# Will this change to a Trainium2 kernel pass its check?

The kernel runs 4 model parts in a row (deberta, fastc, griffin, zamba) on the 8 cores of one Trainium2 chip. It is written with Tile and Bass and kept as a source tree under src/, which a build step joins into one file. The check builds it, runs it in the instruction-level simulator with the race detector on, and compares the outputs with a reference. The source before the change passes.

## The change

~~~diff
--- a/src/common/exchange.py
+++ b/src/common/exchange.py
@@ -1,6 +1,6 @@
 from contextlib import contextmanager
 ALL = [list(range(8))]
-TRANSFERS = 40
+TRANSFERS = 48
 @contextmanager
 def open_exchange(k, landing):
     with k.tc.collective(replica_groups=ALL, shared_outs=[t[:] for t in landing], sems=TRANSFERS) as cc:
@@ -15,6 +15,9 @@
 def receive(k, ticket, hold=False):
     sem, n, dst = ticket
     k.cc.wait_inc(sem, n, acquire=[dst], block_collective=hold)
+def receive_all(k, tickets, hold=False):
+    for ticket in tickets:
+        receive(k, ticket, hold)
 def signal(k, release):
     sem = next_sem(k)
     return sem, k.cc.remote_sem_update_broadcast(sem, release=[t[:] for t in release]).ins.remote_sem_inc()
--- a/src/griffin/gates.py
+++ b/src/griffin/gates.py
@@ -20,12 +20,11 @@
     psum = {("r", 1): ps(0)[0:B, :], ("i", 1): ps(0)[B : 2 * B, :], ("r", 0): ps(1), ("i", 0): ps(2)}
     ready = {("r", 1): p + 1, ("i", 1): p + 1, ("r", 0): p + 2, ("i", 0): p + 3}
     def view(x, tile):
-        return k["g_" + x + "ab"[tile]][0 : SIZES[tile], 0:M]
+        return k[f"g_{x}{t}{'ab'[tile]}"][0 : SIZES[tile], :]
     def tanh_half(kind, tile):
         nc.scalar.wait_ge(k.pe, ready[kind, tile])
         out = view("keep" if kind == "r" else "ti", tile)
         nc.scalar.activation(out=out, in_=psum[kind, tile], func=ACT.Tanh, bias=constant(k, 1 if kind == "r" else 2, tile), scale=0.5).then_inc(k.act, 1)
-    nc.scalar.wait_ge(k.dve, v)
     for i, tile in enumerate((1, 0)):
         at, vt = a + 3 * i, v + 3 * i
         tanh_half("r", tile)
@@ -50,10 +49,11 @@
     p, a, v, g = n
     nc, f = k.nc, slice(t * M, t * M + M)
     for i, tile in enumerate((1, 0)):
-        own = lambda x: k["g_" + x + "ab"[tile]][0 : SIZES[tile], 0:M]
+        own = lambda x: k[f"g_{x}{t}{'ab'[tile]}"][0 : SIZES[tile], :]
         trail, side = (k["g_" + x + "ab"[tile]][0 : SIZES[tile], :] for x in ("trail", "side"))
-        nc.vector.wait_ge(k.act, a - 1 + i)
-        nc.vector.wait_ge(k.dve, v)
+        if t == 0:
+            nc.vector.wait_ge(k.act, a - 1 + i)
+            nc.vector.wait_ge(k.dve, v)
         nc.vector.scalar_tensor_tensor(out=own("ti"), in0=own("ti"), scalar=0.5, in1=own("root"), op0=ALU.mult, op1=ALU.mult).then_inc(k.dve, 1)
         nc.vector.wait_ge(k.dve, v + 3 * i + 1)
         first = trail[:, M - 1 : M] if t else 0.0
--- a/src/griffin/mlp.py
+++ b/src/griffin/mlp.py
@@ -19,8 +19,6 @@
     p, a, v, g = n
     nc, at, rs = k.nc, 2 * m, k[f"g_rs{t}"][:]
     ps = [k.bank(at + j)[:, 0:M] for j in range(2)]
-    if t:
-        nc.tensor.wait_ge(k.dve, v - 6)
     for j, w in enumerate((gate, up)):
         for c in range(8):
             mm = nc.tensor.matmul(ps[j], lhsT=w(ws, c)[:, m * 128 : m * 128 + 128], rhs=k[f"g_x2{t}"][:, c, :], start=c == 0, stop=c == 7)
@@ -38,6 +36,11 @@
     nc.vector.tensor_tensor(out=own, in0=k["g_gate"][:], in1=ps[1], op=ALU.mult).then_inc(k.dve, 1)
     done[(k.dve, v + 3)] = [own]
     return p + 2, a + 1, v + 3, g
+def hidden_all(k, n, t, ws, done):
+    n = row_scales(k, n, t)
+    for m in range(3):
+        n = hidden(k, n, t, m, ws, done)
+    return n
 def down(k, n, t, ws, done):
     p, a, v, g = n
     nc, w, ps = k.nc, part(ws, UD, 4 * FF, 24, 128), k.bank(6 + t)[:, 0:M]
--- a/src/griffin/plan.py
+++ b/src/griffin/plan.py
@@ -11,25 +11,25 @@
     assert top <= LAST, top - WORK
     end = k.place_all(WORK, OWN_TENSORS)
     assert end <= WORK + 31744, end - WORK
+    k.place_all(WORK, MLP_TENSORS)
     k.place("g_x2T1", (128, M), F32, LAST + 2560)
     k.place_all(LAST - 2048, [t for i in range(2) for t in ((f"y2T{i}", (128, M), BF), (f"y2rows{i}", (128, 2, 128), BF))])
 HALVES = [t for i in range(2) for t in ((f"g_uca{i}", (128, M), BF), (f"g_ucb{i}", (128, M), BF), (f"g_gsa{i}", (128, M), BF), (f"g_gsb{i}", (128, M), BF))]
-HALVES += [t for i in range(2) for t in ((f"g_x2b{i}", (128, M), BF), (f"g_ssrow{i}", (1, M), F32), (f"g_rs{i}", (128, M), F32))]
-HALVES += [(f"g_hid{i}{m}own", (128, M), BF) for i in range(2) for m in range(3)]
+HALVES += [t for i in range(2) for t in ((f"g_x2b{i}", (128, M), BF), (f"g_ssrow{i}", (1, M), F32))]
+HALVES += [(f"g_hid1{m}own", (128, M), BF) for m in range(3)]
 OWN_TENSORS = [
+    *[(f"g_{x}{i}{t}", (128, M), F32) for i in range(2) for x in ("keep", "ti", "root") for t in "ab"],
     ("g_upa", (128, N + 4), BF),
     ("g_upb", (128, N + 4), BF),
     ("g_sidea", (128, N), BF),
     ("g_sideb", (128, N), BF),
-    *[(f"g_{x}{t}", (128, M), F32) for x in ("keep", "ti", "root") for t in "ab"],
     ("g_traila", (128, N), F32),
     ("g_trailb", (128, N), F32),
     ("g_x2T0", (128, M), F32),
     ("g_sq", (128, M), BF),
-    ("g_gate", (128, M), F32),
-    ("g_gel", (128, M), F32),
     *HALVES,
 ]
+MLP_TENSORS = [(x, (128, M), F32) for x in ("g_gate", "g_gel", "g_rs0", "g_rs1")] + [(f"g_hid0{m}own", (128, M), BF) for m in range(3)]
 def channel_rows(at, w, pitch):
     by_core = w.rearrange("(r a) n -> r a n", a=CH)
     out = [("a", at, pitch, by_core[:, 0:A, :])]
--- a/src/schedule.py
+++ b/src/schedule.py
@@ -2,7 +2,7 @@
 from src.common import exchange
 from src.common.arena import BF, Kit
 from src.common.consts import build_consts, place_consts
-from src.common.exchange import gather, hold, receive, scatter, send, signal
+from src.common.exchange import gather, hold, receive, receive_all, scatter, send, signal
 from src.common.section import close, section
 from src.common.stream import Stream
 from src.common.vectors import load_rows
@@ -33,7 +33,7 @@
 from src.zamba import plan as z_plan
 from src.zamba import ssd as z_ssd
 LANDING = ["keys", "values", "f_keys", "f_values", "g_h", "g_x1", *(f"g_{x}{t}{i}" for x in "us" for t in "ab" for i in range(2)), "g_x20", "g_x21", "g_ss80", "g_ss81"]
-LANDING += [*(f"g_hid{t}{m}" for t in range(2) for m in range(3)), "z_x", "z_v0", "z_v1", "z_ss", "y3all0", "y3all1"]
+LANDING += [*(f"g_hid{t}{m}" for t in range(2) for m in range(3)), "z_x", *(f"z_v{h}" for h in range(4)), "z_ss", "y3all0", "y3all1"]
 def run(tc, ins, outs, stack):
     k = Kit(tc, ins, outs, stack)
     place_consts(k)
@@ -135,58 +135,62 @@
     scatter(k, k["g_x1"][:], k["g_xs"][:], "R p S t -> S p R t")
 def griffin(k, ws):
     nc, halves, start = k.nc, range(2), (0, 0, 0, 0)
-    tiles = lambda x: " ".join(f"g_{x}{t}" for t in "ab")
     with section(k, "g_in") as done:
         n = z_fold.fold_in(k, start, ws, z_fold.U)
         n = g_inproj.begin(k, n)
         for t in halves:
             n = g_inproj.branches(k, n, t, ws, done)
-        nc.sync.wait_ge(k.pe, 1)
-        z_loads = z_plan.loads(k)
-        for i in range(3, 5):
-            ws.load(28 + i, z_loads[i], done)
         close(k, done, n, "g_h g_upa g_upb g_diaga g_diagb g_sidea g_sideb w0 w5 w6 banks0 banks1 banks2 banks3")
         n = z_fold.fold_in(k, n, ws, (*z_fold.PG, *z_fold.DT))
         close(k, done, n, "cols2 w4 z_wdt")
     for t in halves:
         gather(k, k[f"g_ub{t}"][:], k[f"g_ucb{t}"][0:32, :], "R (b i) t -> S (R i) b t", b=2)
         gather(k, k[f"g_ua{t}"][:], k[f"g_uca{t}"][:], "R p t -> S p R t")
-    with section(k, "g_recur") as done:
-        for t in halves:
-            n = g_gates.gates(k, n if t else start, t, ws)
-            n = g_gates.recur(k, n, t, done)
-        names = " ".join(f"g_{x}{tile}{t}" for x in ("u", "uc") for tile in "ab" for t in halves)
-        close(k, done, n, f"{names} {tiles('keep')} {tiles('ti')} {tiles('root')} {tiles('trail')} {tiles('side')} w1 g_c banks0 banks1 banks2")
-    for t in halves:
-        gather(k, k[f"g_sb{t}"][:], k[f"g_gsb{t}"][0:32, :], "R (b i) t -> S (R i) b t", b=2)
-        gather(k, k[f"g_sa{t}"][:], k[f"g_gsa{t}"][:], "R p t -> S p R t")
-    with section(k, "g_out") as done:
-        for t in halves:
-            n = g_outproj.project(k, n if t else start, t, ws, done)
-        close(k, done, n, "g_sa0 g_sb0 g_sa1 g_sb1 g_x1 g_x2T0 g_x2T1 g_sq ones w0 banks0 banks3")
+    trail_sides = lambda t: [
+        send(k, k[f"g_sb{t}"][:], k[f"g_gsb{t}"][0:32, :], "R (b i) t -> S (R i) b t", b=2),
+        send(k, k[f"g_sa{t}"][:], k[f"g_gsa{t}"][:], "R p t -> S p R t"),
+    ]
+    sums = lambda t: [send(k, k[f"g_x2{t}"][:], k[f"g_x2b{t}"][:], "R p t -> S p R t"), send(k, k[f"g_ss8{t}"][:], k[f"g_ssrow{t}"][:], "R p t -> S (R p) t")]
+    hid = lambda t: [send(k, k[f"g_hid{t}{m}"][:], k[f"g_hid{t}{m}own"][:], "R p t -> S p R t") for m in range(3)]
+    rows = lambda t: [send(k, k["y2all"][256 * t : 256 * t + 256, :], k[f"y2rows{t}"][:], "R p j f -> S (j p) (R f)")]
+    gate_names = lambda t: f"g_ua{t} g_ub{t} g_uca{t} g_ucb{t} " + " ".join(f"g_{x}{t}{tile}" for x in ("keep", "ti", "root") for tile in "ab")
+    with section(k, "g_gates") as done:
+        n = g_gates.gates(k, start, 0, ws)
+        n = g_gates.recur(k, n, 0, done)
+        nc.sync.wait_ge(k.pe, 1)
+        z_loads = z_plan.loads(k)
+        for i in range(3, 5):
+            ws.load(28 + i, z_loads[i], done)
+        close(k, done, n, gate_names(0) + " g_traila g_trailb g_sidea g_sideb banks0")
+        n = g_gates.gates(k, n, 1, ws)
+        close(k, done, n, gate_names(1) + " w1 g_c banks1 banks2")
+    receive_all(k, trail_sides(0))
+    with section(k, "g_out0") as done:
+        n = g_outproj.project(k, start, 0, ws, done)
+        close(k, done, n, "g_sa0 g_sb0 g_x1 g_x2T0 g_sq ones w0 cols2 banks3")
+        n = g_gates.recur(k, n, 1, done)
+        close(k, done, n, " ".join(f"g_{x}1{tile}" for x in ("keep", "ti", "root") for tile in "ab") + " g_traila g_trailb g_sidea g_sideb")
+    receive_all(k, sums(0) + trail_sides(1))
+    with section(k, "g_mlp0") as done:
+        n = g_mlp.hidden_all(k, start, 0, ws, done)
+        close(k, done, n, "g_x20 g_ss80 g_rs0 g_gate g_gel g_c ones32 w2 w3 banks0 banks1 banks2 banks3")
+    receive_all(k, hid(0))
+    with section(k, "g_out1") as done:
+        n = g_outproj.project(k, start, 1, ws, done)
+        close(k, done, n, "g_sa1 g_sb1 g_x1 g_x2T1 g_sq ones w0 banks0")
         n = z_fold.fold_in(k, n, ws, z_fold.Z)
         close(k, done, n, "cols2 w7 w8")
-    for t in halves:
-        gather(k, k[f"g_x2{t}"][:], k[f"g_x2b{t}"][:], "R p t -> S p R t")
-        gather(k, k[f"g_ss8{t}"][:], k[f"g_ssrow{t}"][:], "R p t -> S (R p) t")
-    with section(k, "g_mlp") as done:
-        for t in halves:
-            n = g_mlp.row_scales(k, n if t else start, t)
-            for m in range(3):
-                n = g_mlp.hidden(k, n, t, m, ws, done)
-        close(k, done, n, "g_x20 g_x21 g_ss80 g_ss81 g_rs0 g_rs1 g_gate g_gel g_c ones32 w2 w3 banks0 banks1 banks2 banks3")
-    hid = lambda t: [send(k, k[f"g_hid{t}{m}"][:], k[f"g_hid{t}{m}own"][:], "R p t -> S p R t") for m in range(3)]
-    for ticket in hid(0):
-        receive(k, ticket)
     with section(k, "g_down0") as done:
         n = g_mlp.down(k, start, 0, ws, done)
+        close(k, done, n, "g_hid00 g_hid01 g_hid02 g_x2T0 ident w3 banks2 banks3")
+    ahead = sums(1)
+    receive_all(k, [send(k, k["z_x"][:], k["y2T0"][:], "R p t -> S p R t")], hold=True)
+    receive_all(k, ahead)
+    with section(k, "g_mlp1") as done:
+        n = g_mlp.hidden_all(k, start, 1, ws, done)
         nc.scalar.preload_act_table_set("natural_log_exp_and_others")
-        close(k, done, n, "g_hid00 g_hid01 g_hid02 g_x2T0 ident w3 banks2 banks3")
-    receive(k, send(k, k["z_x"][:], k["y2T0"][:], "R p t -> S p R t"), hold=True)
-    for ticket in hid(1):
-        receive(k, ticket)
-    rows = lambda t: send(k, k["y2all"][256 * t : 256 * t + 256, :], k[f"y2rows{t}"][:], "R p j f -> S (j p) (R f)")
-    receive(k, rows(0))
+        close(k, done, n, "g_x21 g_ss81 g_rs1 g_gate g_gel g_c ones32 w2 w3 banks0 banks1 banks2 banks3")
+    receive_all(k, hid(1) + rows(0))
     gather(k, k["y1all"][:, :], k["y1"][4:100, :], "R p f -> S (R p) f")
     return rows
 def zamba(k, ws, rows):
@@ -199,8 +203,8 @@
         n = z_ssd.mix(k, n, done)
         names = "z_x z_sq z_rs z_gate z_tmp z_up z_val z_put z_get z_link z_fade z_m z_ssown z_s z_diag z_tri z_skip z_headf z_eps z_wdt ones"
         close(k, done, n, names + " w4 w5 w7 banks0 banks1 banks2 banks3")
-    for i in range(2):
-        gather(k, k[f"z_v{i}"][:], k[f"z_own{i}"][:], "R p h t -> S p R h t")
+    for h in range(4):
+        gather(k, k[f"z_v{h}"][:], k[f"z_own{h}"][:], "R p t -> S p R t")
     gather(k, k["z_ss"][:], k["z_ssown"][:], "R p i -> S p R i")
     mine = k["y2all"][0:256, bass.ds((k.pid_sp % 4) * 256, 256)].rearrange("(j p) n -> p j n", p=128)
     nc.sync.dma_start(out=k["z_res"][:], in_=mine)
@@ -210,12 +214,12 @@
     with section(k, "g_down1") as done:
         n = g_mlp.down(k, (0, 0, 0, 0), 1, ws, done)
         close(k, done, n, "g_hid10 g_hid11 g_hid12 g_x2T1 ident w3 banks2 banks3")
-    receive(k, rows(1))
+    receive_all(k, rows(1))
     store(k, 2, slice(256, 512))
     with section(k, "z_out") as done:
         n = z_fold.fold_out(k, (0, 0, 0, 0), ws)
         n = z_outproj.project(k, n, ws, done)
-        close(k, done, n, "z_v0 z_v1 z_ss z_s z_res half cols2 w9 w10 banks0 banks1")
+        close(k, done, n, "z_v0 z_v1 z_v2 z_v3 z_ss z_s z_res half cols2 w9 w10 banks0 banks1")
     for j in range(2):
         gather(k, k[f"y3all{j}"][:], k[f"y3{j}"][:], "R p n -> S p R n")
         out = k.outs[3][128 * j : 128 * j + 128, :].rearrange("p (r n) -> p r n", n=256)
--- a/src/zamba/fold.py
+++ b/src/zamba/fold.py
@@ -21,7 +21,7 @@
         nc.vector.wait_ge(k.act, a + i + 1)
         nc.vector.scalar_tensor_tensor(out=lo, in0=lo, scalar=k["cols2"][:, at : at + 1], in1=hi, op0=ALU.mult, op1=ALU.add).then_inc(k.dve, 1)
     return p, a + len(steps), v + len(steps), g
-ORDER = [4 * r + h for h0 in (0, 2) for r in range(8) for h in (h0, h0 + 1)]
+ORDER = [4 * r + h for h in range(4) for r in range(8)]
 def fold_out(k, n, ws):
     p, a, v, g = n
     for c in ORDER:
--- a/src/zamba/outproj.py
+++ b/src/zamba/outproj.py
@@ -12,11 +12,11 @@
     for half in range(2):
         nc.tensor.wait_ge(k.dve, v - 16 * (1 - half))
         for i in range(2):
-            for r in range(8):
-                for h in range(2):
+            for h in range(2):
+                for r in range(8):
                     c = H * r + 2 * half + h
                     w = ws.view(FIRST + WO + c // 16, 16, OWN)[:, c % 16, :]
-                    lhsT = k[f"z_v{half}"][:, r, h, 128 * i : 128 * i + 128]
+                    lhsT = k[f"z_v{2 * half + h}"][:, r, 128 * i : 128 * i + 128]
                     mm = nc.tensor.matmul(k.bank(2 * i)[:, 0:OWN], lhsT=lhsT, rhs=w, start=half == r == h == 0, stop=half == h == 1 and r == 7)
             if half:
                 mm.then_inc(k.pe, 1)
--- a/src/zamba/plan.py
+++ b/src/zamba/plan.py
@@ -3,10 +3,11 @@
 from src.zamba.config import CH, E, H, N, OWN, TAPS, TILES
 def place(k):
     k.place_all(LAST + 5248 + 2048, [("z_wdt", (128, 16, H), BF), ("z_heads", (128, 3, H), BF)])
-    k.place_all(GA + 12288, [("z_x", (128, 8, N), BF)])
-    k.place_all(GB, [("z_v0", (128, 8, 2, N), BF), ("z_v1", (128, 8, 2, N), BF), ("z_ss", (128, 8, 2), F32)])
-    k.place("y3all0", (128, 8, OWN), BF, GA + 12288)
-    k.place("y3all1", (128, 8, OWN), BF, GB + 18432)
+    k.place("z_x", (128, 8, N), BF, GB)
+    k.place("y3all0", (128, 8, OWN), BF, GB)
+    k.place("y3all1", (128, 8, OWN), BF, GB + 5120)
+    k.place_all(GB + 10240, [*[(f"z_v{h}", (128, 8, N), BF) for h in range(3)], ("z_ss", (128, 8, 2), F32)])
+    k.place("z_v3", (128, 8, N), BF, GA + 12288)
     k.place("z_diag", (128, TAPS * TILES, 128), BF, GA + 18432)
     k.place("z_tri", (128, 2, N), F32, WORK + 31744)
     k.place_all(WORK + 37952, [("z_skip", (128, H, E), BF), ("z_headf", (128, 3, H), F32), ("z_eps", (128, 2), F32)])
@@ -24,8 +25,7 @@
     ("z_get", (128, N), BF),
     ("z_link", (128, 384), F32),
     ("z_fade", (128, 2, 384), F32),
-    ("z_own0", (128, 2, N), BF),
-    ("z_own1", (128, 2, N), BF),
+    *[(f"z_own{h}", (128, N), BF) for h in range(H)],
     ("z_ssown", (128, 2), F32),
     ("z_s", (128, 96), F32),
     ("y30", (128, OWN), BF),
--- a/src/zamba/ssd.py
+++ b/src/zamba/ssd.py
@@ -8,7 +8,7 @@
 def mix(k, n, done):
     p, a, v, g = n
     nc, s = k.nc, k["z_s"]
-    own = lambda h: k[f"z_own{h // 2}"][:, h % 2, :]
+    own = lambda h: k[f"z_own{h}"][:]
     def run(h):
         if h >= 2:
             nc.tensor.wait_ge(k.dve, v + GAP[h - 2])
@@ -60,19 +60,18 @@
     weight(3)
     gated(2)
     gated(3)
-    for i in range(2):
-        nc.scalar.wait_ge(k.dve, v + GATED[2 * i + 1])
-        nc.scalar.activation(out=k["z_sq"][:, 2 * i : 2 * i + 2, :], in_=k[f"z_own{i}"][:], func=ACT.Square).then_inc(k.act, 1)
+    for h in range(H):
+        nc.scalar.wait_ge(k.dve, v + GATED[h])
+        nc.scalar.activation(out=k["z_sq"][:, h, :], in_=own(h), func=ACT.Square).then_inc(k.act, 1)
     col = k.bank(4)[:, 0:2]
-    nc.tensor.wait_ge(k.act, a + 6)
+    nc.tensor.wait_ge(k.act, a + 8)
     for i in range(2):
         for h in range(H):
             mm = nc.tensor.matmul(col[:, i : i + 1], lhsT=k["z_sq"][:, h, 128 * i : 128 * i + 128], rhs=k["ones"][:, 0:1], start=h == 0, stop=h == H - 1)
     mm.then_inc(k.pe, 1)
     nc.vector.wait_ge(k.pe, p + 9)
     nc.vector.tensor_copy(out=k["z_ssown"][:], in_=col).then_inc(k.dve, 1)
-    for i in range(2):
-        done.setdefault((k.dve, v + GATED[2 * i + 1]), []).append(k[f"z_own{i}"][:])
-        done.setdefault((k.act, a + 5 + i), []).append(k[f"z_own{i}"][:])
-    return p + 9, a + 6, v + 21, g
+    for h in range(H):
+        done[(k.dve, v + GATED[h])] = [own(h)]
+    return p + 9, a + 8, v + 21, g
 
~~~

## Review

The diff reorders the griffin section in src/schedule.py into g_gates, g_out0, g_mlp0, g_out1, g_down0 and g_mlp1, and moves tiles in both plan files. This look, following the hunks at lines 2, 33 and 135, asks which tiles are landed, when each placement is called, and what runs before griffin.

~~~text
$ cat -n src/schedule.py | sed -n '30,109p'
30	from src.zamba import inproj as z_inproj
31	from src.zamba import load as z_load
32	from src.zamba import outproj as z_outproj
33	from src.zamba import plan as z_plan
34	from src.zamba import ssd as z_ssd
35	LANDING = ["keys", "values", "f_keys", "f_values", "g_h", "g_x1", *(f"g_{x}{t}{i}" for x in "us" for t in "ab" for i in range(2)), "g_x20", "g_x21", "g_ss80", "g_ss81"]
36	LANDING += [*(f"g_hid{t}{m}" for t in range(2) for m in range(3)), "z_x", "z_v0", "z_v1", "z_ss", "y3all0", "y3all1"]
37	def run(tc, ins, outs, stack):
38	    k = Kit(tc, ins, outs, stack)
39	    place_consts(k)
40	    ws = Stream(k)
41	    d_plan.place(k)
42	    f_plan.place(k)
43	    g_plan.place(k)
44	    z_plan.place(k)
45	    for i in range(3):
46	        k.t[f"y{i}all"] = k.nc.dram_tensor(f"y{i}all", list(outs[i].shape), BF)
47	    stack.enter_context(tc.manual_schedule())
48	    with exchange.open_exchange(k, [k[n] for n in (*LANDING, "y0all", "y1all", "y2all")]):
49	        fastc(k, ws, deberta(k, ws))
50	        zamba(k, ws, griffin(k, ws))
51	def deberta(k, ws):
52	    nc, loads = k.nc, d_plan.loads(k.ins)
53	    with section(k, "d_keys") as done:
54	        ws.load(0, loads[0], done)
55	        ws.load(1, loads[1], done)
56	        k.pid_act, k.pid_sp = nc.scalar.partition_id(), nc.sync.partition_id()
57	        d_load.load_rows(k, done)
58	        d_load.load_bias(k, 0)
59	        done[(k.got[4], 48)] = [k["pos0"][:]]
60	        ws.load(2, loads[2], done)
61	        n = build_consts(k)
62	        n = d_qkv.turn_x(k, n)
63	        n = d_qkv.keys(k, n, ws, done)
64	        n = d_qkv.queries(k, n, ws)
65	        n = d_qkv.values(k, n, ws, done)
66	        f_load.load_small(k, done)
67	        close(k, done, n, "ident twice rev ones ones32 half cols0 stat x16 xT qT vrows vrows2 w0 w1 w2 banks0 banks1 banks2 banks3")
68	    gather(k, k["keys"][:], k["keys_own"][:], "R p m t -> S p R m t")
69	    gather(k, k["values"][:], k["values_own"][0:96, :], "R (c i) f -> S (R i) c f", c=6)
70	    with section(k, "d_main") as done:
71	        nc.sync.wait_ge(k.scored, 1)
72	        for j in range(1, 4):
73	            d_load.load_bias(k, j)
74	        for i in range(3, 8):
75	            ws.load(i, loads[i], done)
76	        load_rows(k, k["vrows2"], g_load.rows(k) + z_load.rows(k), k.got[1])
77	        z_load.load_small(k, k.got[3])
78	        done[(k.got[3], 16 * 4)] = [k["z_wdt"][:], k["z_heads"][:]]
79	        for i in range(8, 12):
80	            ws.load(i, loads[i], done)
81	        n = d_attention.attend(k, (0, 0, 0, 0))
82	        n = d_ffn.project(k, n, ws)
83	        f_plan.load_behind_deberta(k, ws, done, n)
84	        n = d_ffn.normed(k, n)
85	        n = f_load.turn_small(k, n)
86	        n = d_ffn.ffn(k, n, ws)
87	        close(k, done, n, d_plan.MAIN + " " + f_plan.PREPARED + " ident rev ones half cols0 stat banks0 banks1 banks2 banks3")
88	    return signal(k, [k[name] for name in "pos0 pos1 pos2 pos3 row_bo row_bdown row_gm row_bm".split()])
89	def fastc(k, ws, past_deberta):
90	    nc = k.nc
91	    with section(k, "f_first") as done:
92	        n = f_ffn.first_norm(k, (0, 0, 0, 0))
93	        n = f_ffn.half_step(k, n, 24, ws, "f1", F1UP, F1DOWN, k["y0"])
94	        n = f_load.diagonals(k, n)
95	        n = z_load.constants(k, n)
96	        n = g_load.diagonals(k, n)
97	        n = g_load.constants(k, n)
98	        n = f_ffn.normed(k, n, 6, True, "a")
99	        n = f_qkv.qkv(k, n, ws, done)
100	        names = " cols2 g_c g_diaga g_diagb z_heads z_headf z_eps z_skip z_tri z_diag ident twice ones half stat w0 w1 w2 w3 w4 w5"
101	        close(k, done, n, f_plan.FIRST_PART + names + " banks0 banks1 banks2 banks3")
102	    hold(k, past_deberta)
103	    keys = send(k, k["f_keys"][:], k["f_keys_own"][:], "R p m t -> S p R m t")
104	    values = send(k, k["f_values"][:], k["f_values_own"][0:96, :], "R (c i) f -> S (R i) c f", c=6)
105	    receive(k, keys)
106	    receive(k, values, hold=True)
107	    gather(k, k["y0all"][:, :], k["y0"][4:100, :], "R p f -> S (R p) f")
108	    z_loads = z_plan.loads(k)
109	    with section(k, "f_attention") as done:
~~~

Those lines showed that LANDING, with y0all, y1all and y2all, lists the collective buffers, that run calls each plan's place once, and that fastc closes names through section close. This look, following the griffin hunk of the diff, asks what the rest of fastc and griffin open, wait on, and close in the unchanged source.

~~~text
$ cat -n src/schedule.py | sed -n '109,188p'
109	    with section(k, "f_attention") as done:
110	        n = f_attention.attend(k, (0, 0, 0, 0), ws)
111	        nc.sync.wait_ge(k.scored, 13)
112	        f_plan.load_rest(k, ws, done)
113	        for i, parts in enumerate(g_plan.loads(k.ins)):
114	            ws.load(24 + i, parts, done)
115	        ws.load(28, z_loads[0], done)
116	        nc.sync.wait_ge(k.pe, n[0])
117	        ws.load(29, z_loads[1], done)
118	        close(k, done, n, f_plan.ATTENTION + " ident ones stat banks0 banks1 banks2 banks3")
119	    with section(k, "f_rest") as done:
120	        nc.gpsimd.memset(k["fu2"][:], 0.0).then_inc(k.pool, 1)
121	        n = f_ffn.normed(k, (0, 0, 0, 1), 0, False, "c")
122	        n = f_conv.gated(k, n, ws)
123	        nc.sync.wait_ge(k.pe, n[0])
124	        ws.load(30, z_loads[2], done)
125	        n = f_conv.convolve(k, n, ws)
126	        n = f_ffn.normed(k, n, 1, False, "f2")
127	        n = f_ffn.half_step(k, n, 40, ws, "f2", F2UP, F2DOWN, k["fx"])
128	        n = g_load.fold_in(k, n, ws)
129	        n = g_load.fold_mlp(k, n, ws)
130	        n = f_finish.finish(k, n)
131	        n = g_handover.prepare(k, n, done)
132	        names = " cols2 ident twice ones half stat w0 w2 w3 w7 w8 w9 w10 w11 banks0 banks1 banks2 banks3"
133	        close(k, done, n, f_plan.REST + names)
134	    gather(k, k["g_h"][:], k["g_hs"][:], "R p c t -> S p R c t")
135	    scatter(k, k["g_x1"][:], k["g_xs"][:], "R p S t -> S p R t")
136	def griffin(k, ws):
137	    nc, halves, start = k.nc, range(2), (0, 0, 0, 0)
138	    tiles = lambda x: " ".join(f"g_{x}{t}" for t in "ab")
139	    with section(k, "g_in") as done:
140	        n = z_fold.fold_in(k, start, ws, z_fold.U)
141	        n = g_inproj.begin(k, n)
142	        for t in halves:
143	            n = g_inproj.branches(k, n, t, ws, done)
144	        nc.sync.wait_ge(k.pe, 1)
145	        z_loads = z_plan.loads(k)
146	        for i in range(3, 5):
147	            ws.load(28 + i, z_loads[i], done)
148	        close(k, done, n, "g_h g_upa g_upb g_diaga g_diagb g_sidea g_sideb w0 w5 w6 banks0 banks1 banks2 banks3")
149	        n = z_fold.fold_in(k, n, ws, (*z_fold.PG, *z_fold.DT))
150	        close(k, done, n, "cols2 w4 z_wdt")
151	    for t in halves:
152	        gather(k, k[f"g_ub{t}"][:], k[f"g_ucb{t}"][0:32, :], "R (b i) t -> S (R i) b t", b=2)
153	        gather(k, k[f"g_ua{t}"][:], k[f"g_uca{t}"][:], "R p t -> S p R t")
154	    with section(k, "g_recur") as done:
155	        for t in halves:
156	            n = g_gates.gates(k, n if t else start, t, ws)
157	            n = g_gates.recur(k, n, t, done)
158	        names = " ".join(f"g_{x}{tile}{t}" for x in ("u", "uc") for tile in "ab" for t in halves)
159	        close(k, done, n, f"{names} {tiles('keep')} {tiles('ti')} {tiles('root')} {tiles('trail')} {tiles('side')} w1 g_c banks0 banks1 banks2")
160	    for t in halves:
161	        gather(k, k[f"g_sb{t}"][:], k[f"g_gsb{t}"][0:32, :], "R (b i) t -> S (R i) b t", b=2)
162	        gather(k, k[f"g_sa{t}"][:], k[f"g_gsa{t}"][:], "R p t -> S p R t")
163	    with section(k, "g_out") as done:
164	        for t in halves:
165	            n = g_outproj.project(k, n if t else start, t, ws, done)
166	        close(k, done, n, "g_sa0 g_sb0 g_sa1 g_sb1 g_x1 g_x2T0 g_x2T1 g_sq ones w0 banks0 banks3")
167	        n = z_fold.fold_in(k, n, ws, z_fold.Z)
168	        close(k, done, n, "cols2 w7 w8")
169	    for t in halves:
170	        gather(k, k[f"g_x2{t}"][:], k[f"g_x2b{t}"][:], "R p t -> S p R t")
171	        gather(k, k[f"g_ss8{t}"][:], k[f"g_ssrow{t}"][:], "R p t -> S (R p) t")
172	    with section(k, "g_mlp") as done:
173	        for t in halves:
174	            n = g_mlp.row_scales(k, n if t else start, t)
175	            for m in range(3):
176	                n = g_mlp.hidden(k, n, t, m, ws, done)
177	        close(k, done, n, "g_x20 g_x21 g_ss80 g_ss81 g_rs0 g_rs1 g_gate g_gel g_c ones32 w2 w3 banks0 banks1 banks2 banks3")
178	    hid = lambda t: [send(k, k[f"g_hid{t}{m}"][:], k[f"g_hid{t}{m}own"][:], "R p t -> S p R t") for m in range(3)]
179	    for ticket in hid(0):
180	        receive(k, ticket)
181	    with section(k, "g_down0") as done:
182	        n = g_mlp.down(k, start, 0, ws, done)
183	        nc.scalar.preload_act_table_set("natural_log_exp_and_others")
184	        close(k, done, n, "g_hid00 g_hid01 g_hid02 g_x2T0 ident w3 banks2 banks3")
185	    receive(k, send(k, k["z_x"][:], k["y2T0"][:], "R p t -> S p R t"), hold=True)
186	    for ticket in hid(1):
187	        receive(k, ticket)
188	    rows = lambda t: send(k, k["y2all"][256 * t : 256 * t + 256, :], k[f"y2rows{t}"][:], "R p j f -> S (j p) (R f)")
~~~

This look, following the hunk on OWN_TENSORS and MLP_TENSORS in src/griffin/plan.py, asks at which offsets the griffin landing buffers and own tensors lie, and which bounds the asserts set.

~~~text
$ cat -n src/griffin/plan.py | sed -n '1,70p'
1	from src.common.arena import BF, F32, GA, GB, LAST, WORK
2	from src.griffin.config import A, B, CH, FF, FIRST, GU, KC, M, N, PART, TAPS, UD
3	def place(k):
4	    branches = lambda kind, t: [(f"g_{kind}a{t}", (128, 8, M), BF), (f"g_{kind}b{t}", (128, 2, M), BF)]
5	    k.place_all(GA, [("g_h", (128, 8, 4, PART), BF), *branches("s", 0), *branches("s", 1), ("g_x1", (128, 8, PART), BF)])
6	    k.place_all(GB, [*branches("u", 0), *branches("u", 1)])
7	    k.place_all(GB, [t for i in range(2) for t in ((f"g_x2{i}", (128, 8, M), BF), (f"g_ss8{i}", (8, M), F32))])
8	    k.place_all(GB + 10240, [(f"g_hid0{m}", (128, 8, M), BF) for m in range(3)])
9	    k.place_all(GA, [(f"g_hid1{m}", (128, 8, M), BF) for m in range(3)])
10	    top = k.place_all(WORK + 34304, [("g_diaga", (128, TAPS, A), BF), ("g_diagb", (128, TAPS, B), BF), ("g_hs", (128, 4, PART), BF), ("g_xs", (128, 8, PART), BF), ("g_c", (128, 16), F32)])
11	    assert top <= LAST, top - WORK
12	    end = k.place_all(WORK, OWN_TENSORS)
13	    assert end <= WORK + 31744, end - WORK
14	    k.place("g_x2T1", (128, M), F32, LAST + 2560)
15	    k.place_all(LAST - 2048, [t for i in range(2) for t in ((f"y2T{i}", (128, M), BF), (f"y2rows{i}", (128, 2, 128), BF))])
16	HALVES = [t for i in range(2) for t in ((f"g_uca{i}", (128, M), BF), (f"g_ucb{i}", (128, M), BF), (f"g_gsa{i}", (128, M), BF), (f"g_gsb{i}", (128, M), BF))]
17	HALVES += [t for i in range(2) for t in ((f"g_x2b{i}", (128, M), BF), (f"g_ssrow{i}", (1, M), F32), (f"g_rs{i}", (128, M), F32))]
18	HALVES += [(f"g_hid{i}{m}own", (128, M), BF) for i in range(2) for m in range(3)]
19	OWN_TENSORS = [
20	    ("g_upa", (128, N + 4), BF),
21	    ("g_upb", (128, N + 4), BF),
22	    ("g_sidea", (128, N), BF),
23	    ("g_sideb", (128, N), BF),
24	    *[(f"g_{x}{t}", (128, M), F32) for x in ("keep", "ti", "root") for t in "ab"],
25	    ("g_traila", (128, N), F32),
26	    ("g_trailb", (128, N), F32),
27	    ("g_x2T0", (128, M), F32),
28	    ("g_sq", (128, M), BF),
29	    ("g_gate", (128, M), F32),
30	    ("g_gel", (128, M), F32),
31	    *HALVES,
32	]
33	def channel_rows(at, w, pitch):
34	    by_core = w.rearrange("(r a) n -> r a n", a=CH)
35	    out = [("a", at, pitch, by_core[:, 0:A, :])]
36	    return out + [("b", at + (8 + i) * pitch, pitch, by_core[:, A + 16 * i : A + 16 * i + 16, :]) for i in range(2)]
37	def loads(ins):
38	    w = lambda n: ins["griffin_w_" + n][:, :]
39	    out = [[("", 0, A, w("u")[:, 0:A]), ("", 8 * A, A, w("y")[:, 0:A]), ("", 16 * A, 2 * B, w("u")[:, A:CH]), ("", 16 * A + B, 2 * B, w("y")[:, A:CH])]]
40	    r, i = w("r"), w("i")
41	    at = 2 * KC * A
42	    out += [channel_rows(0, r[:, 0:A], A) + channel_rows(KC * A, i[:, 0:A], A) + channel_rows(at, r[:, A:CH], 2 * B) + channel_rows(at + B, i[:, A:CH], 2 * B)]
43	    out[0] += channel_rows(AT_O, w("o"), 128)
44	    out += [[("", 0, FF, w("mgate")), ("", 8 * FF, FF, w("mup")[0:512, :])], [("", 0, FF, w("mup")[512:1024, :]), ("", 4 * FF, 128, w("mdown"))]]
45	    return out
46	AT_O = 16 * A + 16 * B
47	def part(ws, load, at, blocks, width):
48	    return ws.slots[(FIRST + load) % len(ws.slots)][:, at : at + blocks * width].rearrange("p (c n) -> p c n", n=width)
49	def gate(ws, c):
50	    return part(ws, GU, 0, 8, FF)[:, c, :]
51	def up(ws, c):
52	    return part(ws, GU, 8 * FF, 4, FF)[:, c, :] if c < 4 else part(ws, UD, 0, 4, FF)[:, c - 4, :]
~~~

The plan lines put g_x2 and g_ss8 at GB, g_hid0 at GB+10240 and own tensors at WORK. The schedule lines showed one source section per stage. This look, following close, section and place in them, asks how src/common defines those, and what the arena bounds are.

~~~text
$ grep -rnE '^(WORK|LAST|GA|GB|[A-Z_0-9, ]+ = )|def |sem_clear|next_sem|barrier|wait_inc|release|acquire|done\b|for .*(names|split)' src/common
src/common/norm.py:2:ALU = mybir.AluOpType
src/common/norm.py:3:ACT = mybir.ActivationFunctionType
src/common/norm.py:4:def one_row(k, row, T):
src/common/norm.py:7:def begin_rows(k, out, res, row, eye):
src/common/norm.py:8:    T = out.shape[0]
src/common/norm.py:11:def begin_turned(k, out, xT, row):
src/common/norm.py:12:    T = out.shape[0]
src/common/norm.py:16:def stats(k, n, parts, first):
src/common/norm.py:22:def deviation(k, n, parts, rows, eps):
src/common/norm.py:32:def center(k, n, norm, x, rows, width):
src/common/norm.py:45:def scale_turned(k, n, out, rows, chunks, gain, bias):
src/common/norm.py:56:def spread(k, n, out, row, bank):
src/common/norm.py:67:def finish_rows(k, n, out, x, tmp, gain, bias, parts):
src/common/norm.py:70:    T = out.shape[0]
src/common/section.py:3:def section(k, name):
src/common/section.py:4:    done = {}
src/common/section.py:5:    with k.tc.tile_critical(name=name, done=done):
src/common/section.py:6:        yield done
src/common/section.py:7:def close(k, done, n, names):
src/common/section.py:8:    tensors = [k[name] for name in names.split()]
src/common/section.py:11:            done.setdefault((sem, count), []).extend(t[:] for t in tensors)
src/common/arena.py:2:BF = mybir.dt.bfloat16
src/common/arena.py:3:F32 = mybir.dt.float32
src/common/arena.py:4:U8 = mybir.dt.uint8
src/common/arena.py:5:SLOT = 9216
src/common/arena.py:6:SLOTS = 12
src/common/arena.py:7:RING = 0
src/common/arena.py:8:CONST = RING + SLOT * SLOTS
src/common/arena.py:9:GA = CONST + 4096
src/common/arena.py:10:GB = GA + 24576
src/common/arena.py:11:WORK = GB + 24576
src/common/arena.py:12:LAST = WORK + 41312
src/common/arena.py:13:END = WORK + 48896
src/common/arena.py:15:    def __init__(self, tc, ins, outs, stack):
src/common/arena.py:25:    def place(self, name, shape, dtype, offset):
src/common/arena.py:33:    def place_all(self, start, table):
src/common/arena.py:41:    def __getitem__(self, name):
src/common/arena.py:43:    def bank(self, i):
src/common/arena.py:45:    def bank16(self, i):
src/common/stream.py:3:    def __init__(self, k):
(81 lines in all)
~~~

The grep gave GB 24576 bytes, SLOTS 12, and close adding tensors under a semaphore count to done; the semaphore reset stayed unshown. This look, following the src/griffin/gates.py hunks, asks which waits order keep, ti, root, trail and side tiles, and what recur for half 1 relies on without its guards.

~~~text
$ cat -n src/griffin/gates.py | sed -n '1,75p'
1	from concourse import mybir
2	from src.griffin.config import A, B, KC, M, WRI
3	from src.griffin.load import constant
4	from src.griffin.plan import part
5	ALU = mybir.AluOpType
6	ACT = mybir.ActivationFunctionType
7	SIZES = (A, B)
8	def block(k, kind, t, c):
9	    return k[f"g_{kind}a{t}"][:, c, :] if c < 8 else k[f"g_{kind}b{t}"][:, c - 8, :]
10	def gates(k, n, t, ws):
11	    p, a, v, g = n
12	    nc, bank = k.nc, 3 * t
13	    nc.scalar.preload_act_table_set("exp_and_others")
14	    for j, (at, width) in enumerate(((2 * KC * A, 2 * B), (0, A), (KC * A, A))):
15	        w = part(ws, WRI, at, KC, width)
16	        for c in range(KC):
17	            mm = nc.tensor.matmul(k.bank(bank + j)[0:width, 0:M], lhsT=w[:, c, :], rhs=block(k, "u", t, c), start=c == 0, stop=c == KC - 1)
18	        mm.then_inc(k.pe, 1)
19	    ps = lambda j: k.bank(bank + j)[:, 0:M]
20	    psum = {("r", 1): ps(0)[0:B, :], ("i", 1): ps(0)[B : 2 * B, :], ("r", 0): ps(1), ("i", 0): ps(2)}
21	    ready = {("r", 1): p + 1, ("i", 1): p + 1, ("r", 0): p + 2, ("i", 0): p + 3}
22	    def view(x, tile):
23	        return k["g_" + x + "ab"[tile]][0 : SIZES[tile], 0:M]
24	    def tanh_half(kind, tile):
25	        nc.scalar.wait_ge(k.pe, ready[kind, tile])
26	        out = view("keep" if kind == "r" else "ti", tile)
27	        nc.scalar.activation(out=out, in_=psum[kind, tile], func=ACT.Tanh, bias=constant(k, 1 if kind == "r" else 2, tile), scale=0.5).then_inc(k.act, 1)
28	    nc.scalar.wait_ge(k.dve, v)
29	    for i, tile in enumerate((1, 0)):
30	        at, vt = a + 3 * i, v + 3 * i
31	        tanh_half("r", tile)
32	        c, keep, root = constant(k, 0, tile), view("keep", tile), view("root", tile)
33	        nc.scalar.wait_ge(k.act, at + 1)
34	        nc.scalar.activation(out=keep, in_=keep, func=ACT.Exp, bias=c, scale=c).then_inc(k.act, 1)
35	        tanh_half("i", tile)
36	        nc.vector.wait_ge(k.act, at + 2)
37	        nc.vector.scalar_tensor_tensor(out=root, in0=keep, scalar=-1.0, in1=keep, op0=ALU.mult, op1=ALU.mult).then_inc(k.dve, 1)
38	        nc.vector.wait_ge(k.dve, vt + 1)
39	        nc.vector.tensor_scalar(out=root, in0=root, scalar1=1.0, scalar2=2.0**-100, op0=ALU.add, op1=ALU.max).then_inc(k.dve, 1)
40	        nc.vector.wait_ge(k.act, at + 3)
41	        ti = view("ti", tile)
42	        uc = k[f"g_uc{'ab'[tile]}{t}"][0 : SIZES[tile], :]
43	        nc.vector.scalar_tensor_tensor(out=ti, in0=ti, scalar=1.0, in1=uc, op0=ALU.add, op1=ALU.mult).then_inc(k.dve, 1)
44	    nc.scalar.preload_act_table(ACT.Sqrt)
45	    for i, tile in enumerate((1, 0)):
46	        nc.scalar.wait_ge(k.dve, v + 3 * i + 2)
47	        nc.scalar.activation(out=view("root", tile), in_=view("root", tile), func=ACT.Sqrt).then_inc(k.act, 1)
48	    return p + 3, a + 8, v + 6, g
49	def recur(k, n, t, done):
50	    p, a, v, g = n
51	    nc, f = k.nc, slice(t * M, t * M + M)
52	    for i, tile in enumerate((1, 0)):
53	        own = lambda x: k["g_" + x + "ab"[tile]][0 : SIZES[tile], 0:M]
54	        trail, side = (k["g_" + x + "ab"[tile]][0 : SIZES[tile], :] for x in ("trail", "side"))
55	        nc.vector.wait_ge(k.act, a - 1 + i)
56	        nc.vector.wait_ge(k.dve, v)
57	        nc.vector.scalar_tensor_tensor(out=own("ti"), in0=own("ti"), scalar=0.5, in1=own("root"), op0=ALU.mult, op1=ALU.mult).then_inc(k.dve, 1)
58	        nc.vector.wait_ge(k.dve, v + 3 * i + 1)
59	        first = trail[:, M - 1 : M] if t else 0.0
60	        nc.vector.tensor_tensor_scan(out=trail[:, f], data0=own("keep"), data1=own("ti"), initial=first, op0=ALU.mult, op1=ALU.add).then_inc(k.dve, 1)
61	        nc.vector.wait_ge(k.dve, v + 3 * i + 2)
62	        gs = k[f"g_gs{'ab'[tile]}{t}"]
63	        nc.vector.tensor_tensor(out=gs[0 : SIZES[tile], :], in0=trail[:, f], in1=side[:, f], op=ALU.mult).then_inc(k.dve, 1)
64	        done[(k.dve, v + 3 * i + 3)] = [gs[:]]
65	    return p, a, v + 6, g
~~~

This look, following the src/griffin/mlp.py hunks, asks which PSUM banks row_scales, hidden and down use, which counts guard them, and what the removed wait at k.dve v - 6 protected.

~~~text
$ cat -n src/griffin/mlp.py | sed -n '1,70p'
1	from concourse import mybir
2	from src.griffin.config import D, FF, M, UD
3	from src.griffin.plan import gate, part, up
4	ALU = mybir.AluOpType
5	ACT = mybir.ActivationFunctionType
6	def row_scales(k, n, t):
7	    p, a, v, g = n
8	    nc, rs, ps = k.nc, k[f"g_rs{t}"][:], k.bank(6 + t)[:, 0:M]
9	    nc.scalar.preload_act_table_set("natural_log_exp_and_others")
10	    nc.tensor.matmul(ps, lhsT=k["ones32"][0:8, :], rhs=k[f"g_ss8{t}"][:], start=True, stop=True).then_inc(k.pe, 1)
11	    nc.scalar.wait_ge(k.pe, p + 1)
12	    nc.scalar.activation(out=rs, in_=ps, func=ACT.Ln, scale=1.0 / D, bias=k["g_c"][:, 8:9]).then_inc(k.act, 1)
13	    nc.scalar.wait_ge(k.act, a + 1)
14	    nc.scalar.activation(out=rs, in_=rs, func=ACT.Exp, scale=-0.5).then_inc(k.act, 1)
15	    nc.scalar.preload_act_table(ACT.Gelu_apprx_tanh)
16	    nc.vector.wait_ge(k.act, a + 2)
17	    return p + 1, a + 2, v, g
18	def hidden(k, n, t, m, ws, done):
19	    p, a, v, g = n
20	    nc, at, rs = k.nc, 2 * m, k[f"g_rs{t}"][:]
21	    ps = [k.bank(at + j)[:, 0:M] for j in range(2)]
22	    if t:
23	        nc.tensor.wait_ge(k.dve, v - 6)
24	    for j, w in enumerate((gate, up)):
25	        for c in range(8):
26	            mm = nc.tensor.matmul(ps[j], lhsT=w(ws, c)[:, m * 128 : m * 128 + 128], rhs=k[f"g_x2{t}"][:, c, :], start=c == 0, stop=c == 7)
27	        mm.then_inc(k.pe, 1)
28	    nc.vector.wait_ge(k.pe, p + 1)
29	    nc.vector.wait_ge(k.dve, v)
30	    nc.vector.tensor_tensor(out=k["g_gate"][:], in0=ps[0], in1=rs, op=ALU.mult).then_inc(k.dve, 1)
31	    nc.scalar.wait_ge(k.dve, v + 1)
32	    nc.scalar.activation(out=k["g_gel"][:], in_=k["g_gate"][:], func=ACT.Gelu_apprx_tanh).then_inc(k.act, 1)
33	    nc.vector.wait_ge(k.act, a + 1)
34	    nc.vector.tensor_tensor(out=k["g_gate"][:], in0=k["g_gel"][:], in1=rs, op=ALU.mult).then_inc(k.dve, 1)
35	    nc.vector.wait_ge(k.dve, v + 2)
36	    nc.vector.wait_ge(k.pe, p + 2)
37	    own = k[f"g_hid{t}{m}own"][:]
38	    nc.vector.tensor_tensor(out=own, in0=k["g_gate"][:], in1=ps[1], op=ALU.mult).then_inc(k.dve, 1)
39	    done[(k.dve, v + 3)] = [own]
40	    return p + 2, a + 1, v + 3, g
41	def down(k, n, t, ws, done):
42	    p, a, v, g = n
43	    nc, w, ps = k.nc, part(ws, UD, 4 * FF, 24, 128), k.bank(6 + t)[:, 0:M]
44	    for m in range(3):
45	        for r in range(8):
46	            mm = nc.tensor.matmul(ps, lhsT=w[:, 3 * r + m, :], rhs=k[f"g_hid{t}{m}"][:, r, :], start=m == r == 0, stop=m == 2 and r == 7)
47	    mm.then_inc(k.pe, 1)
48	    y2T, rows = k[f"y2T{t}"], k.bank16(4 + t)[:, 0:M]
49	    nc.vector.wait_ge(k.pe, p + 1)
50	    nc.vector.tensor_tensor(out=y2T[:], in0=ps, in1=k[f"g_x2T{t}"][:], op=ALU.add).then_inc(k.dve, 1)
51	    nc.tensor.wait_ge(k.dve, v + 1)
52	    for j in range(2):
53	        mm = nc.tensor.transpose(rows[:, j * 128 : j * 128 + 128], y2T[:, j * 128 : j * 128 + 128], k["ident"][:])
54	    mm.then_inc(k.pe, 1)
55	    nc.scalar.wait_ge(k.pe, p + 2)
56	    nc.scalar.copy(out=k[f"y2rows{t}"][:], in_=rows.rearrange("p (j f) -> p j f", f=128)).then_inc(k.act, 1)
57	    done[(k.act, a + 1)] = [k[f"y2rows{t}"][:]]
58	    done.setdefault((k.dve, v + 1), []).append(y2T[:])
59	    done.setdefault((k.pe, p + 2), []).append(y2T[:])
60	    return p + 2, a + 1, v + 1, g
~~~

The src/common grep showed that close hands tensors to done at a count. This look, following receive and signal in the diff of src/common/exchange.py, asks how next_sem hands out the 48 semaphores.

~~~text
$ cat -n src/common/exchange.py | sed -n '1,60p'
1	from contextlib import contextmanager
2	ALL = [list(range(8))]
3	TRANSFERS = 40
4	@contextmanager
5	def open_exchange(k, landing):
6	    with k.tc.collective(replica_groups=ALL, shared_outs=[t[:] for t in landing], sems=TRANSFERS) as cc:
7	        k.cc, k.sent = cc, 0
8	        yield
9	def next_sem(k):
10	    k.sent += 1
11	    return k.cc.sems[k.sent - 1]
12	def send(k, dst, src, pattern, **sizes):
13	    sem = next_sem(k)
14	    return sem, k.cc.remote_dma_broadcast_einops(dst, src, remote_sem=sem, repeat=pattern, sizes=sizes or None), dst
15	def receive(k, ticket, hold=False):
16	    sem, n, dst = ticket
17	    k.cc.wait_inc(sem, n, acquire=[dst], block_collective=hold)
18	def signal(k, release):
19	    sem = next_sem(k)
20	    return sem, k.cc.remote_sem_update_broadcast(sem, release=[t[:] for t in release]).ins.remote_sem_inc()
21	def hold(k, ticket):
22	    k.cc.wait_inc(*ticket, block_collective=True)
23	def gather(k, dst, src, pattern, **sizes):
24	    receive(k, send(k, dst, src, pattern, **sizes))
25	def scatter(k, dst, src, pattern):
26	    sem = next_sem(k)
27	    n = k.cc.remote_dma_broadcast_einops(dst, src, remote_sem=sem, rearrange=pattern)
28	    k.cc.wait_inc(sem, n, acquire=[dst])
~~~

The exchange lines gave one semaphore per transfer in order, and the mlp lines gave banks 0 to 5 per half with row_scales at 6 + t, so the dropped wait guarded banks across halves. This look, following project in the griffin hunk, asks which banks, tiles and counts src/griffin/outproj.py uses per half, since g_out0 closes banks3 and g_out1 closes banks0.

~~~text
$ cat -n src/griffin/outproj.py | sed -n '1,50p'
1	from concourse import mybir
2	from src.griffin.config import COLS, KC, M, WUY
3	from src.griffin.gates import block
4	from src.griffin.plan import AT_O, part
5	ALU = mybir.AluOpType
6	ACT = mybir.ActivationFunctionType
7	BANKS = ((6, 7), (0, 1))
8	def project(k, n, t, ws, done):
9	    p, a, v, g = n
10	    nc, w, ps = k.nc, part(ws, WUY, AT_O, KC, 128), k.bank(BANKS[t][0])[:, 0:M]
11	    for c in (8, 9, *range(8)):
12	        mm = nc.tensor.matmul(ps, lhsT=w[:, c, :], rhs=block(k, "s", t, c), start=c == 8, stop=c == 7)
13	    mm.then_inc(k.pe, 1)
14	    x1 = k["g_x1"][:].rearrange("p r t -> p (r t)")[:, t * M : t * M + M]
15	    bias = k["cols2"][:, COLS["b_o"] : COLS["b_o"] + 1]
16	    nc.vector.wait_ge(k.pe, p + 1)
17	    for name in ("g_x2b", "g_x2T"):
18	        nc.vector.scalar_tensor_tensor(out=k[f"{name}{t}"][:], in0=ps, scalar=bias, in1=x1, op0=ALU.add, op1=ALU.add).then_inc(k.dve, 1)
19	    nc.scalar.wait_ge(k.dve, v + 1)
20	    nc.tensor.wait_ge(k.act, a)
21	    nc.scalar.wait_ge(k.pe, p)
22	    nc.scalar.activation(out=k["g_sq"][:], in_=k[f"g_x2b{t}"][:], func=ACT.Square).then_inc(k.act, 1)
23	    row = k.bank(BANKS[t][1])[0:1, 0:M]
24	    nc.tensor.wait_ge(k.act, a + 1)
25	    nc.tensor.matmul(row, lhsT=k["ones"][:, 0:1], rhs=k["g_sq"][:], start=True, stop=True).then_inc(k.pe, 1)
26	    nc.scalar.wait_ge(k.pe, p + 2)
27	    nc.scalar.copy(out=k[f"g_ssrow{t}"][:], in_=row).then_inc(k.act, 1)
28	    done[(k.dve, v + 1)] = [k[f"g_x2b{t}"][:]]
29	    done[(k.act, a + 2)] = [k[f"g_ssrow{t}"][:]]
30	    return p + 2, a + 2, v + 2, g
~~~

Open hazards are recur for half 1 without its guards and entry waits between sections. This look, following tile_critical in src/common/section.py, asks which places in docs define its entry waits.

~~~text
$ grep -rnE 'tile_critical|manual_schedule|block_collective' docs
(library or docs, not printed)
~~~

Lines 7 and 15 of src/griffin/outproj.py gave banks 6, 7 and 0, 1 and the cols2 read. This look, following z_x, z_v3, y3all0 and z_own in the diff, asks which live tiles share their bytes in src/zamba/plan.py.

~~~text
$ cat -n src/zamba/plan.py | sed -n '1,60p'
1	from concourse import bass
2	from src.common.arena import BF, F32, GA, GB, LAST, WORK
3	from src.zamba.config import CH, E, H, N, OWN, TAPS, TILES
4	def place(k):
5	    k.place_all(LAST + 5248 + 2048, [("z_wdt", (128, 16, H), BF), ("z_heads", (128, 3, H), BF)])
6	    k.place_all(GA + 12288, [("z_x", (128, 8, N), BF)])
7	    k.place_all(GB, [("z_v0", (128, 8, 2, N), BF), ("z_v1", (128, 8, 2, N), BF), ("z_ss", (128, 8, 2), F32)])
8	    k.place("y3all0", (128, 8, OWN), BF, GA + 12288)
9	    k.place("y3all1", (128, 8, OWN), BF, GB + 18432)
10	    k.place("z_diag", (128, TAPS * TILES, 128), BF, GA + 18432)
11	    k.place("z_tri", (128, 2, N), F32, WORK + 31744)
12	    k.place_all(WORK + 37952, [("z_skip", (128, H, E), BF), ("z_headf", (128, 3, H), F32), ("z_eps", (128, 2), F32)])
13	    end = k.place_all(WORK, OWN_TENSORS)
14	    assert end <= WORK + 28736, end - WORK
15	    k.place("z_m", (128, H, 384), BF, WORK)
16	OWN_TENSORS = [
17	    ("z_sq", (128, 8, N), BF),
18	    ("z_rs", (128, N), F32),
19	    ("z_gate", (128, H, N), BF),
20	    ("z_tmp", (128, H, N), F32),
21	    ("z_up", (128, TILES, N + 4), BF),
22	    ("z_val", (128, 2, CH), BF),
23	    ("z_put", (128, N), BF),
24	    ("z_get", (128, N), BF),
25	    ("z_link", (128, 384), F32),
26	    ("z_fade", (128, 2, 384), F32),
27	    ("z_own0", (128, 2, N), BF),
28	    ("z_own1", (128, 2, N), BF),
29	    ("z_ssown", (128, 2), F32),
30	    ("z_s", (128, 96), F32),
31	    ("y30", (128, OWN), BF),
32	    ("y31", (128, OWN), BF),
33	    ("z_res", (128, 2, OWN), BF),
34	]
35	def group_columns(pid):
36	    return 4096 + (pid // 4) * 128, 4352 + (pid // 4) * 128
37	def loads(k):
38	    w = lambda n: k.ins["zamba_w_" + n]
39	    pid = k.pid_sp
40	    out = [[("", i * 16 * 128, 128, w("u")[:, bass.ds(at, 128)]) for i, at in enumerate(group_columns(pid))]]
41	    u, z = w("u")[:, bass.ds(pid * CH, CH)], w("z")[:, :]
42	    out += [[("", 0, CH, a[1024 * j : 1024 * j + 1024, :])] for a in (u, z) for j in range(2)]
43	    return out + [[("", 0, OWN, w("o")[2048 * j : 2048 * j + 2048, :])] for j in range(2)]
~~~

The plan lines place z_m at WORK on the bytes of z_sq, so the Square writes split by head form a new hazard; z_v0 to z_v3 lie apart from z_x and hid1. This look, following the mix hunk in the diff, asks whether GATED waits in src/zamba/ssd.py put each square after the readers of z_m.

~~~text
$ cat -n src/zamba/ssd.py | sed -n '1,78p'
1	from concourse import mybir
2	from src.zamba.config import E, H, N
3	ALU = mybir.AluOpType
4	ACT = mybir.ActivationFunctionType
5	PARTS = ((0, N), (N, 128))
6	RUN, OUT = (1, 2, 4, 6), (3, 5, 7, 8)
7	GAP, WEIGHT, GATED = (2, 4, 8, 13), (6, 10, 15, 18), (11, 16, 19, 20)
8	def mix(k, n, done):
9	    p, a, v, g = n
10	    nc, s = k.nc, k["z_s"]
11	    own = lambda h: k[f"z_own{h // 2}"][:, h % 2, :]
12	    def run(h):
13	        if h >= 2:
14	            nc.tensor.wait_ge(k.dve, v + GAP[h - 2])
15	        for i in range(2):
16	            da = s[:, 16 + H * i + h : 17 + H * i + h].to_broadcast([128, 128])
17	            mm = nc.tensor.matmul(k.bank(2 + h % 2)[:, 0:N], lhsT=da, rhs=k["z_tri"][:, i, :], start=i == 0, stop=i == 1)
18	        mm.then_inc(k.pe, 1)
19	    def gap(h):
20	        nc.vector.wait_ge(k.pe, p + RUN[h])
21	        for i, (lo, width) in enumerate(PARTS):
22	            at = s[:, 24 + H * i + h : 25 + H * i + h]
23	            out, src = k["z_fade"][:, h % 2, lo : lo + width], k.bank(2 + h % 2)[:, N - width : N]
24	            nc.vector.tensor_scalar(out=out, in0=src, scalar1=at, scalar2=0.0, op0=ALU.subtract, op1=ALU.min).then_inc(k.dve, 1)
25	        nc.scalar.wait_ge(k.dve, v + GAP[h])
26	        fade = k["z_fade"][:, h % 2, :]
27	        nc.scalar.activation(out=fade, in_=fade, func=ACT.Exp).then_inc(k.act, 1)
28	    def weight(h):
29	        nc.vector.wait_ge(k.act, a + h + 1)
30	        for i, (lo, width) in enumerate(PARTS):
31	            dt, f = s[:, 8 + H * i + h : 9 + H * i + h], slice(lo, lo + width)
32	            nc.vector.scalar_tensor_tensor(out=k["z_m"][:, h, f], in0=k["z_fade"][:, h % 2, f], scalar=dt, in1=k["z_link"][:, f], op0=ALU.mult, op1=ALU.mult).then_inc(k.dve, 1)
33	        out, m, skip = k.bank(6 + h % 2)[:, 0:N], k["z_m"][:, h, :], k["z_skip"][:, h, :]
34	        val = lambda i: k["z_val"][:, i, h * E : h * E + E]
35	        nc.tensor.wait_ge(k.dve, v + (WEIGHT[h] if h < 2 else max(WEIGHT[h], GATED[h - 2])))
36	        nc.tensor.matmul(out, lhsT=val(0), rhs=m[:, 0:N], start=True, stop=False)
37	        nc.tensor.matmul(out[:, 0:128], lhsT=val(0), rhs=skip, start=False, stop=False)
38	        nc.tensor.matmul(out[:, 128:256], lhsT=val(1), rhs=m[:, N:384], start=False, stop=False)
39	        nc.tensor.matmul(out[:, 128:256], lhsT=val(1), rhs=skip, start=False, stop=True).then_inc(k.pe, 1)
40	    def gated(h):
41	        nc.vector.wait_ge(k.pe, p + OUT[h])
42	        nc.vector.tensor_tensor(out=own(h), in0=k.bank(6 + h % 2)[:, 0:N], in1=k["z_gate"][:, h, :], op=ALU.mult).then_inc(k.dve, 1)
43	    nc.scalar.preload_act_table(ACT.Exp)
44	    nc.vector.wait_ge(k.dve, v)
45	    nc.tensor.wait_ge(k.dve, v)
46	    nc.tensor.wait_ge(k.act, a)
47	    run(0)
48	    run(1)
49	    gap(0)
50	    gap(1)
51	    weight(0)
52	    run(2)
53	    gap(2)
54	    weight(1)
55	    run(3)
56	    gated(0)
57	    gap(3)
58	    weight(2)
59	    gated(1)
60	    weight(3)
61	    gated(2)
62	    gated(3)
63	    for i in range(2):
64	        nc.scalar.wait_ge(k.dve, v + GATED[2 * i + 1])
65	        nc.scalar.activation(out=k["z_sq"][:, 2 * i : 2 * i + 2, :], in_=k[f"z_own{i}"][:], func=ACT.Square).then_inc(k.act, 1)
66	    col = k.bank(4)[:, 0:2]
67	    nc.tensor.wait_ge(k.act, a + 6)
68	    for i in range(2):
69	        for h in range(H):
70	            mm = nc.tensor.matmul(col[:, i : i + 1], lhsT=k["z_sq"][:, h, 128 * i : 128 * i + 128], rhs=k["ones"][:, 0:1], start=h == 0, stop=h == H - 1)
71	    mm.then_inc(k.pe, 1)
72	    nc.vector.wait_ge(k.pe, p + 9)
73	    nc.vector.tensor_copy(out=k["z_ssown"][:], in_=col).then_inc(k.dve, 1)
74	    for i in range(2):
75	        done.setdefault((k.dve, v + GATED[2 * i + 1]), []).append(k[f"z_own{i}"][:])
76	        done.setdefault((k.act, a + 5 + i), []).append(k[f"z_own{i}"][:])
77	    return p + 9, a + 6, v + 21, g
~~~

The ssd lines closed the z_m question: squares at 512-byte steps follow GATED waits, whose PE counts follow the readers of z_m 0, 1 and 2. This look, following the ORDER and z_v hunks, asks which column fold_out uses per block, and which lines in src/zamba still touch z_v or z_own.

~~~text
$ grep -rnE 'z_v[0-9{]|z_own|z_x"|ORDER|cols2|ws\.view|def fold|fold_out|WO\b|^(H|N|OWN|M|TAPS|TILES)\b|then_inc.*a \+|return p, a, v' src/zamba
src/zamba/config.py:1:N = 256
src/zamba/config.py:4:H = 4
src/zamba/config.py:7:TAPS = 4
src/zamba/config.py:8:OWN = 256
src/zamba/config.py:11:WPG, WU, WZ, WO = 0, 1, 3, 5
src/zamba/config.py:12:TILES = 6
src/zamba/inproj.py:9:            lhsT = ws.view(FIRST + WPG, 32, 128)[:, 16 * m + c, :]
src/zamba/inproj.py:11:            lhsT = ws.view(FIRST + (WU if m < TILES else WZ), 8, CH)[:, c, (m - 2) % 4 * 128 : (m - 2) % 4 * 128 + 128]
src/zamba/inproj.py:12:        mm = nc.tensor.matmul(ps, lhsT=lhsT, rhs=k["z_x"][:, c, :], start=c == 0, stop=c == 7)
src/zamba/inproj.py:18:        k.nc.scalar.activation(out=k["z_sq"][:, f, :], in_=k["z_x"][:, f, :], func=ACT.Square).then_inc(k.act, 1)
src/zamba/inproj.py:49:            mm = nc.tensor.matmul(dt[:, i, :], lhsT=k["z_x"][:, c, 128 * i : 128 * i + 128], rhs=k["z_wdt"][:, c, :], start=c == 0, stop=c == 7)
src/zamba/plan.py:6:    k.place_all(GA + 12288, [("z_x", (128, 8, N), BF)])
src/zamba/plan.py:7:    k.place_all(GB, [("z_v0", (128, 8, 2, N), BF), ("z_v1", (128, 8, 2, N), BF), ("z_ss", (128, 8, 2), F32)])
src/zamba/plan.py:27:    ("z_own0", (128, 2, N), BF),
src/zamba/plan.py:28:    ("z_own1", (128, 2, N), BF),
src/zamba/fold.py:2:from src.zamba.config import CH, COLS, FIRST, OWN, WO, WPG, WU, WZ
src/zamba/fold.py:8:        w, at = ws.view(FIRST + WPG, 32, 128), 16 * (step // 8)
src/zamba/fold.py:13:    return ws.view(FIRST + load, 8, CH)[:, c, :], ws.view(FIRST + load + 1, 8, CH)[:, c, :], c
src/zamba/fold.py:14:def fold_in(k, n, ws, steps):
src/zamba/fold.py:20:        nc.scalar.activation(out=hi, in_=hi, func=ACT.Copy, scale=k["cols2"][:, at + 8 : at + 9]).then_inc(k.act, 1)
src/zamba/fold.py:22:        nc.vector.scalar_tensor_tensor(out=lo, in0=lo, scalar=k["cols2"][:, at : at + 1], in1=hi, op0=ALU.mult, op1=ALU.add).then_inc(k.dve, 1)
src/zamba/fold.py:24:ORDER = [4 * r + h for h0 in (0, 2) for r in range(8) for h in (h0, h0 + 1)]
src/zamba/fold.py:25:def fold_out(k, n, ws):
src/zamba/fold.py:27:    for c in ORDER:
src/zamba/fold.py:28:        w = ws.view(FIRST + WO + c // 16, 16, OWN)[:, c % 16, :]
src/zamba/fold.py:29:        gain = k["cols2"][:, COLS["g_o"] + c : COLS["g_o"] + c + 1]
src/zamba/fold.py:31:    return p, a, v + 32, g
src/zamba/outproj.py:2:from src.zamba.config import FIRST, H, N, OWN, WO
src/zamba/outproj.py:18:                    w = ws.view(FIRST + WO + c // 16, 16, OWN)[:, c % 16, :]
src/zamba/outproj.py:19:                    lhsT = k[f"z_v{half}"][:, r, h, 128 * i : 128 * i + 128]
src/zamba/ssd.py:11:    own = lambda h: k[f"z_own{h // 2}"][:, h % 2, :]
src/zamba/ssd.py:65:        nc.scalar.activation(out=k["z_sq"][:, 2 * i : 2 * i + 2, :], in_=k[f"z_own{i}"][:], func=ACT.Square).then_inc(k.act, 1)
src/zamba/ssd.py:75:        done.setdefault((k.dve, v + GATED[2 * i + 1]), []).append(k[f"z_own{i}"][:])
src/zamba/ssd.py:76:        done.setdefault((k.act, a + 5 + i), []).append(k[f"z_own{i}"][:])
src/zamba/load.py:42:            nc.vector.tensor_scalar(out=k["z_diag"][:, TAPS * tile + j, :], in0=k["ident"][:], scalar1=k["cols2"][:, c : c + 1], scalar2=None, op0=ALU.mult).then_inc(k.dve, 1)
~~~

The grep showed fold_out taking each gain by block number and returning v + 32, so the new ORDER finishes heads 0 and 1 within 16 blocks; the increment's line was not printed. Does the check on the changed kernel confirm that the moved tiles, dropped waits and reordered transfers stay ordered?

## Verdict

1. The change splits griffin by half, moves tiles, drops waits and splits z_v by head.
2. Dropped waits: keep, ti and root get separate tiles per half. recur(1) runs in g_out0, after g_gates closes its tiles at the final counts. Hidden wait v - 6 guarded banks between halves; each half now has its own section, using banks 0 to 5 and 6 + t, closed as banks0 to banks3.
3. WORK: the MLP tiles take 4 x 1024 + 3 x 512 = 5632 bytes, inside the 6 x 1024 = 6144 of half 0's gate tiles, closed in g_gates. recur(1) reads above them.
4. Landing, weighing most: z_x takes GB to GB+4096, over g_ua0 and g_x20; g_x21 begins at GB+5120. Each sender of z_x has received hid(0), the last of it sent after the peers' mlp0. The sender of z_v3 has every z_x, sent after project(1) on each peer's DVE. z_v0 to z_v2 cover hid0, read before z_x is sent. y3all0 covers z_x after z_ss from all cores.
5. z_sq shares bytes with z_m: square h writes 512h to 512h+512, after GATED[h] proves heads up to h were read.
6. fold_out and outproj agree on order.
7. Open, weighed as unlikely to fail: section-entry waits and the limit on 48 semaphores were not read.

Forecast: passes.

## The check

~~~text
tile_stack_deberta_fastc_griffin_zamba.py: 40 modules, 1886 lines
Relative error of output 0 in the simulator: 3.781e-03
Relative error of output 1 in the simulator: 5.708e-03
Relative error of output 2 in the simulator: 8.386e-03
Relative error of output 3 in the simulator: 9.517e-03
1 passed
~~~

## What the pass rests on

The check passed, so the landing order held in the simulator. Step 4 of the verdict rests on z_x leaving GA+12288. This look, following send in src/common/exchange.py, asks where lib defines what a broadcast waits for before it writes to its peers.

~~~text
$ grep -rnE 'def remote_dma_broadcast_einops|def remote_dma_broadcast|shared_outs|block_collective|def wait_inc|def collective' lib/concourse/tile.py
(library or docs, not printed)
~~~

The grep pointed to lib/concourse/tile.py lines 607 to 806, where wait_inc and its block_collective choice are defined. This look, following hold=True on the z_x receive in the diff, asks whether sends between cores are ordered by anything besides such waits, so that a moved z_x would lack an order.

~~~text
$ cat -n lib/concourse/tile.py | sed -n '598,668p'
(library or docs, not printed)
~~~

This look, following the grep result at lines 727 to 806, asks what wait_inc orders with and without block_collective, and whether a later send waits for arrivals that it does not read.

~~~text
$ cat -n lib/concourse/tile.py | sed -n '727,806p'
(library or docs, not printed)
~~~

By the docstring of wait_inc in lib/concourse/tile.py, a wait with block_collective=True holds back this collective's later sends until its semaphore has the count. Does z_x in its former place, over bytes that project for half 1 reads, lack an order between cores?

Placing z_x at GB, over g_x20, puts it on bytes whose readers on every peer finished before that peer sent the last of hid(0), and each sender of z_x has received hid(0). The former place of z_x is GA+12288. If project for half 1 reads bytes there, a peer's read comes after its sends of hid(0) in the program, and z_x is sent before sums(1) is awaited. Nothing then orders one core's z_x with a peer's project, so the race detector should refuse the run.

~~~diff
--- a/src/zamba/plan.py
+++ b/src/zamba/plan.py
@@ -3,7 +3,7 @@
 from src.zamba.config import CH, E, H, N, OWN, TAPS, TILES
 def place(k):
     k.place_all(LAST + 5248 + 2048, [("z_wdt", (128, 16, H), BF), ("z_heads", (128, 3, H), BF)])
-    k.place("z_x", (128, 8, N), BF, GB)
+    k.place("z_x", (128, 8, N), BF, GA + 12288)
     k.place("y3all0", (128, 8, OWN), BF, GB)
     k.place("y3all1", (128, 8, OWN), BF, GB + 5120)
     k.place_all(GB + 10240, [*[(f"z_v{h}", (128, 8, N), BF) for h in range(3)], ("z_ss", (128, 8, 2), F32)])
~~~

Data race: the build should succeed, and the race detector likely raises RaceCondition between a remote write of z_x and a peer's g_out1 access to g_sa1 or g_sb1.

~~~text
tile_stack_deberta_fastc_griffin_zamba.py: 40 modules, 1886 lines
E   concourse.bass_interp.WorkerRaceCondition: Worker process crashed during simulation: 1 (exit code 1), 2 (exit code 1), 3 (exit code 1), 4 (exit code 1), 6 (exit code 1), 7 (exit code 1), 8 (exit code 1)
E   Worker 1 raised bass_rust.RaceCondition: Multi-core race on timed_kernel/z_x_254: prior op issued by core 0, current op issued by core 7 (detected on core 0)
E   WRITE(timed_kernel/z_x_254) without proper synchronization with prior op READ(timed_kernel/g_sb1_184) which is core 0 PE instruction #1127, but this WRITE is only synchronized with core 0 PE instructions through #1125.
E   Prior Instruction I-2845 :  PE Matmult out=[dt.float32@banks0_set:[[1024, 128], [1, 256]]] in=[dt.bfloat16@timed_kernel/g_sb1_184_set+256:[[512, 128], [1, 256]], dt.bfloat16@timed_kernel/w0_104_set+3712:[[4608, 128], [1, 128]]] start_tensor_calc=False stop_tensor_calc=False tile_size=(128, 128) tile_position=(0, 0)  layer=timed_kernel
E   Current Instruction I-2933 :  PL RemoteDMABroadcastHostgenTriggerAnt wait:S[DMAHOSTGEN0_88]>=96 out=[dt.bfloat16@timed_kernel/z_x_254_set:[[2048, 128], [1, 2048]]] in=[dt.bfloat16@timed_kernel/y2T0_248_set:[[256, 128], [1, 256]]] contiguous_bytes=512 remote_sem=157 remote_sem_name=collective_23_88 local_sem_update=SyncUpdate(sync_type='semaphore', id=182, ant_name='DMAHOSTGEN0_88', update_mode='sem-add-imm', update_value=16, update_reg=None) src_stride_d=0 src_stride_i=262144 src_stride_j=0 dst_stride_s=512 dst_stride_i=262144 dst_stride_j=0 dim_i=128 dim_j=1 dst_shared=False cce=0 cce_dtype=0 replica_group_size=8 port_peer_only=False  layer=timed_kernel
E   Prior READ AP: PhysicalAccessPattern(ap=[[512, 128], [1, 256]], offset=256, dtype=dt.bfloat16, dynamic_ap_info=None, memref='timed_kernel/g_sb1_184', memsetref='timed_kernel/g_sb1_184_set', shape_register=None, bass_ap=None)
E   Current WRITE AP: PhysicalAccessPattern(ap=[[2048, 128], [1, 256]], offset=1792, dtype=dt.bfloat16, dynamic_ap_info=None, memref='timed_kernel/z_x_254', memsetref='timed_kernel/z_x_254_set', shape_register=None, bass_ap=None)
E   Shadow view of prior READ:1958
E   Shadow view of current WRITE:1958
E   Prior Instruction Traceback:
E     File "test_sim_stack_deberta_fastc_griffin_zamba.py", line 1161, in test_tile_stack_deberta_fastc_griffin_zamba
E       _rtest()
E     File "test_sim_stack_deberta_fastc_griffin_zamba.py", line 867, in test_tile_stack_deberta_fastc_griffin_zamba
E       _ret = tile_stack_deberta_fastc_griffin_zamba_kernel(tc, ins, outs)
E     File "src/main.py:11, in tile_stack_deberta_fastc_griffin_zamba_kernel
E       schedule__run(tc, ins, outs, stack)
E     File "src/schedule.py:50, in schedule__run
E       schedule__zamba(k, ws, schedule__griffin(k, ws))
E     File "src/schedule.py:179, in schedule__griffin
E       n = griffin_outproj__project(k, start, 1, ws, done)
E     File "src/griffin/outproj.py:12, in griffin_outproj__project
E       mm = nc.tensor.matmul(ps, lhsT=w[:, c, :], rhs=griffin_gates__block(k, "s", t, c), start=c == 8, stop=c == 7)
E   Current Instruction Traceback:
E     File "test_sim_stack_deberta_fastc_griffin_zamba.py", line 1161, in test_tile_stack_deberta_fastc_griffin_zamba
E       _rtest()
E     File "test_sim_stack_deberta_fastc_griffin_zamba.py", line 867, in test_tile_stack_deberta_fastc_griffin_zamba
E       _ret = tile_stack_deberta_fastc_griffin_zamba_kernel(tc, ins, outs)
E     File "src/main.py:11, in tile_stack_deberta_fastc_griffin_zamba_kernel
E       schedule__run(tc, ins, outs, stack)
E     File "src/schedule.py:50, in schedule__run
E       schedule__zamba(k, ws, schedule__griffin(k, ws))
E     File "src/schedule.py:187, in schedule__griffin
E       common_exchange__receive_all(k, [common_exchange__send(k, k["z_x"][:], k["y2T0"][:], "R p t -> S p R t")], hold=True)
E     File "src/common/exchange.py:14, in common_exchange__send
E       return sem, k.cc.remote_dma_broadcast_einops(dst, src, remote_sem=sem, repeat=pattern, sizes=sizes or None), dst
E     File "concourse/tile.py", line 989, in remote_dma_broadcast_einops
E     File "concourse/bass.py", line 830, in remote_dma_broadcast_einops
E   (The other workers' errors are in this exception's `raised`, and on stderr.)
1 failed
~~~

## Why

In src/zamba/plan.py the change moves z_x from GA+12288 to GB, onto the bytes of g_x20. Each peer reads g_x20 in g_mlp0, before its last hid(0) send; a core sends z_x from y2T0, which g_down0 computes from the received hid(0). That version passed. With z_x alone back at GA+12288, the run failed with RaceCondition: core 7's z_x write was unordered with core 0's PE read of g_sb1 in g_out1. That placement also put z_x on z_v3's bytes, but the printed race names g_sb1. The runs do not isolate the dropped waits, the other moved tiles or the z_v split.

In these runs, z_x held where the peers' earlier reads of its landing bytes came before their last hid(0) sends, and failed where project(1)'s read of g_sb1 came after those sends in the program.

Read before the verdict: src/schedule.py:30-109, src/schedule.py:109-188, src/griffin/plan.py:1-70, src/griffin/gates.py:1-75, src/griffin/mlp.py:1-70, src/common/exchange.py:1-60, src/griffin/outproj.py:1-50, src/zamba/plan.py:1-60, src/zamba/ssd.py:1-78.
